# Will this change to a Trainium2 kernel pass its check?

The kernel runs 4 model parts in a row (lintf, samvit, mingru, tinystar) on the 8 cores of one Trainium2 chip. It is written with Tile and Bass and kept as a source tree under src/, which a build step joins into one file. The check builds it, runs it in the instruction-level simulator with the race detector on, and compares the outputs with a reference. The source before the change passes.

## The change

~~~diff
--- a/src/mingru/windows.py
+++ b/src/mingru/windows.py
@@ -26,5 +26,5 @@
     turned = bf16(p.bank[3])[:, 0 : 4 * N].rearrange("p (k r) -> p k r", k=4)
     piece = p.dve.after(m).tensor_copy(t("m.piece"), turned[:, :, 0 : C.SENT])
     low.free, twin.free, high.free, p.bank[3].free = y, s, c, piece
-    return piece, c
+    return piece
 
--- a/src/schedule.py
+++ b/src/schedule.py
@@ -17,7 +17,6 @@
 from src.samvit import plan as s_plan
 from src.samvit import scores as s_scores
 from src.tinystar import attend as t_attend
-from src.tinystar import keys as t_keys
 from src.tinystar import loads as t_loads
 from src.tinystar import mlp as t_mlp
 from src.tinystar import plan as t_plan
@@ -27,7 +26,7 @@
 def fill(p, core):
     m_own, m_late = m_loads.batches(p)
     vec, kn, vn, t_first, t_late = t_loads.batches(p, core)
-    for batches in (l_loads.batches(p), s_loads.batches(p, core), m_own, [vec, kn], m_late, t_first, [vn], t_late):
+    for batches in (l_loads.batches(p), s_loads.batches(p, core), m_own, m_late, [vec, kn], t_first, [vn], t_late):
         p.stream.add(batches)
 def run(tc, ins, outs):
     with ExitStack() as stack, tc.manual_schedule():
@@ -44,45 +43,43 @@
             p.stream.through("s.own", after=states.here)
             y = l_mlp.stage(p, l_mix.stage(p, k, states))
             rows = exchange.swap(p, "rows", t("l.pair")[:, 0, :], t("l.pair")[:, 1, :], y)
-            p.stream.through("s.down0", after=rows.here)
+            p.stream.through("s.up2", after=rows.here)
         with p.section("samvit"):
             s_attend.prepare(p)
             qk, v = s_attend.stage(p, side)
-            exchange.gather(p, "y0", p.gathered["y0"], t("l.pair")[:, 1, :], v)
             m_windows.prepare(p)
             mT = s_scores.stage(p, qk, v)
             heads = exchange.swap(p, "heads", t("s.other"), t("s.mT").rearrange("p j r -> p (j r)"), mT)
-            p.stream.through("m.gate", after=heads.here)
+            p.stream.through("m.wo", after=heads.here)
             s_mlp.early(p, mT)
             part = s_mlp.stage(p, heads)
             halves = exchange.scatter(p, "halves", t("s.halves"), t("s.part"), part, "R (m S j) c -> S (R m j) c", m=4, j=4)
-            p.stream.through("m.up", after=halves.here)
+            p.stream.through("m.gate", after=halves.here)
         with p.section("mingru"):
             m_scan.prepare(p)
-            piece, y1 = m_windows.stage(p, None)
+            piece = m_windows.stage(p, None)
             pieces = exchange.gather(p, "pieces", t("m.pieces"), t("m.piece").rearrange("p k r -> p (k r)"), piece)
-            p.stream.through("t.wv", after=pieces.here)
-            t_keys.turn(p, range(0, 8), (0, 1), t_keys.double(p))
-            warm.spin(p, 1, 7)
+            p.stream.through("m.up", after=pieces.here)
+            warm.spin(p, 1, 9)
             g = m_scan.stage(p, pieces)
             trail = exchange.scatter(p, "trail", t("m.gT"), t("m.g"), g)
-            exchange.gather(p, "y1", p.gathered["y1"], t("m.y1"), y1)
             p.stream.through("t.down", after=trail.here)
             m_mlp.early(p)
-            t_keys.turn(p, range(8, 12), (0, 1))
-            warm.spin(p, 1, 4)
+            warm.spin(p, 1, 6)
             m_mlp.stage(p, trail)
-        outputs.by_rank(p, p.outs[0], p.gathered["y0"])
-        outputs.by_fours(p, p.outs[1], p.gathered["y1"], 0, 16, 0)
         with p.section("tinystar"):
             t_query.prepare(p)
             q, kv = t_query.stage(p)
+            exchange.gather(p, "y0", p.gathered["y0"], t("l.pair")[:, 1, :], None)
+            exchange.gather(p, "y1", p.gathered["y1"], t("m.y1"), None)
             mT = t_attend.stage(p, q, *kv)
             h2 = t_mlp.project(p, mT)
             h2s = exchange.gather(p, "h2s", t("t.h2s"), t("t.h2T").rearrange("p k r -> p (k r)"), h2)
             exchange.gather(p, "y2", p.gathered["y2"], t("m.y2"), h2)
             shares = exchange.scatter(p, "shares", t("t.shares"), t("t.part"), t_mlp.stage(p, h2s), "R p (S c) -> S p R c")
             exchange.gather(p, "all", t("t.all"), t("t.y"), t_total.stage(p, shares))
+        outputs.by_rank(p, p.outs[0], p.gathered["y0"])
+        outputs.by_fours(p, p.outs[1], p.gathered["y1"], 0, 16, 0)
         outputs.by_fours(p, p.outs[2], p.gathered["y2"], 7, 3, 0)
         outputs.by_fours(p, p.outs[2], p.gathered["y2"], 0, 7, 3)
         nc.scalar.dma_start(out=p.outs[3], in_=t("t.all").rearrange("p s c -> p (s c)"))
--- a/src/tinystar/keys.py
+++ b/src/tinystar/keys.py
@@ -9,7 +9,8 @@
             src = t("t.kn")[:, b, 2 * i : 2 * i + 2, :].rearrange("p j e -> p (j e)")
             m = (lane if i == 2 else lane.quiet).transpose(dst[:, i * 128 : i * 128 + 128], src, t("ident"))
         out = t("t.kT")[:, b, :, :].rearrange("p i n -> p (i n)")
-        bank.free = p.dve.after(m).tensor_copy(out, dst) if n % 2 else p.act.after(m).copy(out, dst)
+        bank.free = p.act.after(m).copy(out, dst)
+    return bank.free
 def double(p):
     t = p.t
     return p.dve.tensor_copy(t("t.kn")[64:128, :, 5, :], t("t.kn")[0:64, :, 5, :])
--- a/src/tinystar/query.py
+++ b/src/tinystar/query.py
@@ -4,6 +4,7 @@
 from src.common.turn import bf16
 from src.common.vectors import JOINED, REPEATED, SIX, columns
 from src.tinystar import config as C
+from src.tinystar import keys
 B = C.SEQS
 def prepare(p):
     t, pool = p.t, p.pool
@@ -27,12 +28,15 @@
     return m, dst.rearrange("p (k r) -> p k r", k=6)
 def stage(p):
     t, cols = p.t, p.t("t.cols")
+    doubled = keys.double(p)
     x = t("m.y2")[:B, :]
     root = statistics(p, x, C.CHUNKS, t("stat"), t("mean"), t("root")[:, 0:1], C.EPS, None)
     xn = centred(p, t("t.xn")[:, 0:512], x, t("mean"), t("root")[:, 0:1], root)
+    old = keys.turn(p, range(0, 6), (4, 5), doubled)
     m, src = turned(p, t("t.xn")[:, 0:512], REPEATED, 0, xn)
     hT = affine(p, t("t.hT"), src, C.TILES_A, C.GAIN_A, C.BIAS_A, [m, p.cols_t])
     p.bank[0].free = hT
+    old = keys.turn(p, range(6, 12), (4, 5))
     q, qb = None, p.bank[1]
     for j in range(6):
         q = chain(p, qb.ap[:, j * B : j * B + B], cols_by(t("t.hT"), t("t.wq"), slice(j * 128, j * 128 + 128)), hT)
@@ -48,7 +52,8 @@
             dst, part = t("t.qq")[lo : lo + 64, :, first : first + 6], src[lo : lo + 64, :, :].rearrange("p k r -> p r k")
             marks.append(p.act.after(s, p.zeros).copy(dst, part) if src is swapped else p.dve.after(s, p.zeros).tensor_copy(dst, part))
     p.bank[0].free = marks
-    return marks, new_entries(p, hT)
+    k, v = new_entries(p, hT)
+    return marks, ([old, k], v)
 def new_entries(p, hT):
     t, rows = p.t, p.t("t.rows")
     kb, vb = p.bank[2], p.bank[3]
~~~

## Review

The diff moves the key transposes of src/tinystar/keys.py into stage of src/tinystar/query.py, on bank pair (4, 5), and moves gathers in src/schedule.py. This look at query.py asks which banks, tiles and waits stage and new_entries use around the moved calls, and what becomes of the returned marks.

~~~text
$ cat -n src/tinystar/query.py | sed -n '1,80p'
1	from src.common.isa import ALU, FN
2	from src.common.mm import bias_col, bias_row, chain, cols_by, rows_by
3	from src.common.norm import centred, statistics
4	from src.common.turn import bf16
5	from src.common.vectors import JOINED, REPEATED, SIX, columns
6	from src.tinystar import config as C
7	B = C.SEQS
8	def prepare(p):
9	    t, pool = p.t, p.pool
10	    parts = [(t("t.wide"), JOINED), (t("t.wide"), SIX), (t("t.tall"), [slice(0, 128)])]
11	    p.cols_t = columns(p, t("t.cols"), parts, 7, None, p.act)
12	    pool.tensor_copy(t("t.swap")[:, 0:64], t("ident")[:, 64:128])
13	    pool.tensor_copy(t("t.swap")[:, 64:128], t("ident")[:, 0:64])
14	    pool.tensor_copy(t("t.sel"), t("t.pick"))
15	    p.act.engine.preload_act_table(FN.Exp)
16	    p.zeros = [pool.memset(t("t.qq"), 0.0), pool.memset(t("t.pr")[:, :, 1, 320:384], 0.0)]
17	def affine(p, out, src, tiles, gain, bias, mark):
18	    four = p.t("t.cols")[:, tiles : tiles + 24].rearrange("p (k v) -> p k v", v=4)
19	    column = lambda v: four[:, :, v : v + 1].to_broadcast([128, 6, B])
20	    m = p.dve.after(mark).tensor_tensor(p.t("t.hf"), src, column(gain), ALU.mult)
21	    return p.dve.after(m).tensor_tensor(out, p.t("t.hf"), column(bias), ALU.add)
22	def turned(p, xn, tiles, bank, mark):
23	    dst = bf16(p.bank[bank])[:, 0 : 6 * B]
24	    for n, s in enumerate(tiles):
25	        lane = p.pe.after(mark, p.bank[bank].free)
26	        m = (lane if n == 5 else lane.quiet).transpose(dst[:, n * B : n * B + B], xn[:, s], p.t("ident")[:B, :B])
27	    return m, dst.rearrange("p (k r) -> p k r", k=6)
28	def stage(p):
29	    t, cols = p.t, p.t("t.cols")
30	    x = t("m.y2")[:B, :]
31	    root = statistics(p, x, C.CHUNKS, t("stat"), t("mean"), t("root")[:, 0:1], C.EPS, None)
32	    xn = centred(p, t("t.xn")[:, 0:512], x, t("mean"), t("root")[:, 0:1], root)
33	    m, src = turned(p, t("t.xn")[:, 0:512], REPEATED, 0, xn)
34	    hT = affine(p, t("t.hT"), src, C.TILES_A, C.GAIN_A, C.BIAS_A, [m, p.cols_t])
35	    p.bank[0].free = hT
36	    q, qb = None, p.bank[1]
37	    for j in range(6):
38	        q = chain(p, qb.ap[:, j * B : j * B + B], cols_by(t("t.hT"), t("t.wq"), slice(j * 128, j * 128 + 128)), hT)
39	    out = qb.ap[:, 0 : 6 * B].rearrange("p (k r) -> p k r", k=6)
40	    bias = cols[:, C.BIAS_Q : C.BIAS_Q + 6].rearrange("p (k a) -> p k a", a=1).to_broadcast([128, 6, B])
41	    q = p.dve.after(q).tensor_tensor(t("t.hf"), out, bias, ALU.add)
42	    q = p.dve.after(q).tensor_scalar(t("t.qT"), t("t.hf"), C.SCALE, None, ALU.mult)
43	    s = chain(p, p.bank[0].ap[:, 0 : 6 * B], [(t("t.swap"), t("t.qT").rearrange("p k r -> p (k r)"))], [q, p.bank[0].free])
44	    swapped = p.bank[0].ap[:, 0 : 6 * B].rearrange("p (k r) -> p k r", k=6)
45	    marks = []
46	    for lo, even, odd in ((0, t("t.qT"), swapped), (64, swapped, t("t.qT"))):
47	        for first, src in ((0, even), (6, odd)):
48	            dst, part = t("t.qq")[lo : lo + 64, :, first : first + 6], src[lo : lo + 64, :, :].rearrange("p k r -> p r k")
49	            marks.append(p.act.after(s, p.zeros).copy(dst, part) if src is swapped else p.dve.after(s, p.zeros).tensor_copy(dst, part))
50	    p.bank[0].free = marks
51	    return marks, new_entries(p, hT)
52	def new_entries(p, hT):
53	    t, rows = p.t, p.t("t.rows")
54	    kb, vb = p.bank[2], p.bank[3]
55	    wk = t("t.wk").rearrange("p k a e -> p k (a e)")
56	    k = chain(p, kb.ap[:, 0:B], cols_by(t("t.hT"), wk, slice(0, 128)) + [bias_col(p, rows, C.ROW_K, slice(0, 128), B)], hT)
57	    v = chain(p, vb.ap[:B, 0:64], rows_by(t("t.hT"), t("t.wv"), slice(0, 64)) + [bias_row(p, rows, C.ROW_V, slice(0, 64), B)])
58	    k = p.act.after(k).copy(t("t.kT")[64:128, :, 2, 64], kb.ap[64:128, 0:B])
59	    v = p.act.after(v).copy(t("t.vnew"), vb.ap[:B, 0:64])
60	    kb.free = vb.free = v
61	    return k, p.stream.move(t("t.vn")[64:65, :, 5, :], t("t.vnew"), v)
~~~

query.py 52-61 showed new_entries on banks 2 and 3, writing part of t.kT; its k chain waits on hT, its ACT copies on the PE chains, and its move on the v copy; the marks come back as a pair. Every after() call goes through a lane, so this asks how src/common/lanes.py, likely the home of lanes, turns marks, quiet and tokens into semaphore waits.

~~~text
$ cat -n src/common/lanes.py | sed -n '1,75p'
1	EPOCH = [0]
2	class Mark:
3	    def __init__(self, sem, count):
4	        self.sem, self.count, self.epoch = sem, count, EPOCH[0]
5	class Quiet:
6	    def __init__(self, lane):
7	        self.lane = lane
8	    def __getattr__(self, op):
9	        return lambda *args, **how: self.lane.issue(op, False, args, how)
10	class Lane:
11	    def __init__(self, name, engine, sem):
12	        self.name, self.engine, self.sem = name, engine, sem
13	        self.quiet = Quiet(self)
14	        self.begin()
15	    def begin(self):
16	        self.count, self.covered, self.seen, self.touched = 0, True, {}, {}
17	    def after(self, *marks):
18	        for m in marks:
19	            if isinstance(m, (list, tuple)):
20	                self.after(*m)
21	            elif m is not None and m.epoch == EPOCH[0] and self.seen.get(id(m.sem), 0) < m.count:
22	                self.engine.wait_ge(m.sem, m.count)
23	                self.seen[id(m.sem)] = m.count
24	        return self
25	    def issue(self, op, marked, args, how):
26	        for a in (*args, *how.values()):
27	            tensor = getattr(a, "tensor", None)
28	            if tensor is not None and tensor.name not in self.touched:
29	                self.touched[tensor.name] = a
30	        inst = getattr(self.engine, op)(*args, **how)
31	        self.covered = marked
32	        if not marked:
33	            return None
34	        inst.then_inc(self.sem, 1)
35	        self.count += 1
36	        return Mark(self.sem, self.count)
37	    def __getattr__(self, op):
38	        return lambda *args, **how: self.issue(op, True, args, how)
~~~

lanes.py 21 ignores marks of another EPOCH, and lines 26 to 29 record the first touched access of each tensor per lane, so ordering across sections rests elsewhere. This asks where EPOCH, touched and covered are used, and where section and exchange functions are defined.

~~~text
$ grep -rnE 'EPOCH|touched|\.covered|def (section|through|gather|scatter|swap|move|by_rank|by_fours|spin|turn|add|chain)|gathered|\.begin\(' src
src/tinystar/query.py:22:def turned(p, xn, tiles, bank, mark):
src/tinystar/keys.py:2:def turn(p, seqs, banks, ready=None):
src/schedule.py:38:        p.gathered = slots.gathered(p)
src/schedule.py:51:            exchange.gather(p, "y0", p.gathered["y0"], t("l.pair")[:, 1, :], v)
src/schedule.py:69:            exchange.gather(p, "y1", p.gathered["y1"], t("m.y1"), y1)
src/schedule.py:75:        outputs.by_rank(p, p.outs[0], p.gathered["y0"])
src/schedule.py:76:        outputs.by_fours(p, p.outs[1], p.gathered["y1"], 0, 16, 0)
src/schedule.py:83:            exchange.gather(p, "y2", p.gathered["y2"], t("m.y2"), h2)
src/schedule.py:86:        outputs.by_fours(p, p.outs[2], p.gathered["y2"], 7, 3, 0)
src/schedule.py:87:        outputs.by_fours(p, p.outs[2], p.gathered["y2"], 0, 7, 3)
src/common/mm.py:1:def chain(p, out, steps, ready=None, part=None):
src/common/slots.py:15:def gathered(p):
src/common/slots.py:16:    return {n: p.nc.dram_tensor("gathered_" + n, list(s), BF16)[:, :, :] for n, s in OUTPUTS.items()}
src/common/turn.py:4:def turn(p, src, banks, tiles, ready):
src/common/warm.py:1:def spin(p, bank, count, after=None):
src/common/outputs.py:1:def by_rank(p, out, gathered):
src/common/outputs.py:2:    p.nc.sync.dma_start(out=out.rearrange("(r p) f -> p r f", p=128), in_=gathered)
src/common/outputs.py:3:def by_fours(p, out, gathered, first, count, at):
src/common/outputs.py:5:    mine = gathered.rearrange("(m j) r f -> m j r f", j=4)
src/common/stream.py:11:        self.begin()
src/common/stream.py:14:    def add(self, batches):
src/common/stream.py:16:    def through(self, name, after=None):
src/common/stream.py:36:    def move(self, dst, src, ready):
src/common/lanes.py:1:EPOCH = [0]
src/common/lanes.py:4:        self.sem, self.count, self.epoch = sem, count, EPOCH[0]
src/common/lanes.py:14:        self.begin()
src/common/lanes.py:16:        self.count, self.covered, self.seen, self.touched = 0, True, {}, {}
src/common/lanes.py:21:            elif m is not None and m.epoch == EPOCH[0] and self.seen.get(id(m.sem), 0) < m.count:
src/common/lanes.py:28:            if tensor is not None and tensor.name not in self.touched:
src/common/lanes.py:29:                self.touched[tensor.name] = a
src/common/lanes.py:31:        self.covered = marked
src/common/exchange.py:20:def gather(p, name, every, mine, ready):
src/common/exchange.py:22:def scatter(p, name, out, mine, ready, pattern="R p S f -> S p R f", **sizes):
src/common/exchange.py:24:def swap(p, name, theirs, mine, ready):
src/common/program.py:3:from src.common.lanes import EPOCH, Lane
src/common/program.py:25:    def section(self, name):
src/common/program.py:27:        EPOCH[0] += 1
src/common/program.py:30:                lane.begin()
src/common/program.py:33:            self.stream.begin()
src/common/program.py:40:                assert lane.covered, f"{name}: the last instructions of {lane.name} raise nothing"
(41 lines in all)
~~~

The list named program.py 25 to 40 for sections, stream.py for through and move, exchange.py for gather. An assert at program.py line 40 demands that each lane ends raised. This asks what a section does on entry and exit with touched tensors and the semaphores.

~~~text
$ cat -n src/common/program.py | sed -n '1,75p'
1	from contextlib import contextmanager
2	from src.common.arena import Arena
3	from src.common.lanes import EPOCH, Lane
4	from src.common.stream import Stream
5	class Bank:
6	    def __init__(self, ap):
7	        self.ap, self.free = ap, None
8	class Program:
9	    def __init__(self, tc, ins, outs, plan, stack):
10	        self.tc, self.nc = tc, tc.nc
11	        nc = tc.nc
12	        self.ins = {k: v[tuple(slice(None) for _ in v.shape)] for k, v in ins.items()}
13	        self.outs = [v[:, :] for v in outs]
14	        engines = dict(pe=nc.tensor, act=nc.scalar, dve=nc.vector, pool=nc.gpsimd)
15	        self.lanes = {k: Lane(k, e, tc.alloc_semaphore("lane_" + k)) for k, e in engines.items()}
16	        self.pe, self.act, self.dve, self.pool = (self.lanes[k] for k in engines)
17	        self.arena = Arena(tc, plan, stack)
18	        self.pairs = self.arena.pairs
19	        self.bank = [Bank(self.pairs[i // 2][:, i % 2, :]) for i in range(8)]
20	        self.stream = Stream(self)
21	        self.entered = False
22	    def t(self, name):
23	        return self.arena.ap(name)
24	    @contextmanager
25	    def section(self, name):
26	        done = {}
27	        EPOCH[0] += 1
28	        with self.tc.tile_critical(name=name, done=done):
29	            for lane in self.lanes.values():
30	                lane.begin()
31	            for bank in self.bank:
32	                bank.free = None
33	            self.stream.begin()
34	            self.finished, self.foreign = {}, []
35	            yield
36	            self.stream.finish(done)
37	            for sem, count, ap in self.foreign:
38	                done.setdefault((sem, count), []).append(whole(ap))
39	            for lane in self.lanes.values():
40	                assert lane.covered, f"{name}: the last instructions of {lane.name} raise nothing"
41	                if lane.count:
42	                    late = [whole(a) for n, a in lane.touched.items() if n not in self.finished]
43	                    done.setdefault((lane.sem, lane.count), []).extend(late)
44	            for tensor, mark in self.finished.values():
45	                done.setdefault((mark.sem, mark.count), []).append(tensor)
46	    def finish(self, ap, mark):
47	        self.finished[ap.tensor.name] = (whole(ap), mark)
48	def whole(ap):
49	    t = ap.tensor
50	    return t[tuple(slice(None) for _ in t.shape)]
~~~

The same list placed the load stream in src/common/stream.py, lines 11 to 36; the diff reorders fill and changes four through names. This asks how add, through and move order transfers, which queue and waits they take, and what happens to batches named before or after another.

~~~text
$ cat -n src/common/stream.py | sed -n '1,60p'
1	from src.common.lanes import Mark
2	RING = 24
3	class Batch:
4	    def __init__(self, name, loads, queue="sync"):
5	        self.name, self.loads, self.queue = name, loads, queue
6	class Stream:
7	    def __init__(self, program):
8	        self.nc = program.nc
9	        self.ring = [program.tc.alloc_semaphore(f"load{i}") for i in range(RING)]
10	        self.order, self.issued = [], 0
11	        self.begin()
12	    def begin(self):
13	        self.count, self.live, self.done = [0] * RING, {}, []
14	    def add(self, batches):
15	        self.order += batches
16	    def through(self, name, after=None):
17	        if after is not None:
18	            self.nc.sync.wait_ge(after.sem, after.count)
19	        while True:
20	            batch = self.order.pop(0)
21	            self.issue(batch)
22	            if batch.name == name:
23	                return
24	    def issue(self, batch):
25	        slot = self.issued % RING
26	        self.issued += 1
27	        engine = getattr(self.nc, batch.queue)
28	        if self.count[slot]:
29	            engine.wait_ge(self.ring[slot], self.count[slot])
30	        for dst, src in batch.loads:
31	            engine.dma_start(out=dst, in_=src).then_inc(self.ring[slot], 16)
32	        self.count[slot] += 16 * len(batch.loads)
33	        mark = self.live[batch.name] = Mark(self.ring[slot], self.count[slot])
34	        self.done += [(mark, dst) for dst, _ in batch.loads]
35	        return mark
36	    def move(self, dst, src, ready):
37	        self.nc.scalar.wait_ge(ready.sem, ready.count)
38	        mark = self.issue(Batch("move", [(dst, src)], "scalar"))
39	        self.done.append((mark, src))
40	        return mark
41	    def mark(self, *names):
42	        return [self.live.get(n) for n in names]
43	    def finish(self, done):
44	        for mark, ap in self.done:
45	            t = ap.tensor
46	            done.setdefault((mark.sem, mark.count), []).append(t[tuple(slice(None) for _ in t.shape)])
~~~

The two files showed that a section passes tensors to Tile through done, and that through pops batches in fill order up to the named batch. The listed exchange.py has gather at line 20. Which lane or queue does it use, does it accept ready None, and is its source registered as touched or foreign?

~~~text
$ cat -n src/common/exchange.py | sed -n '1,50p'
1	from concourse.replica_groups import get_cc_xor_peer_info
2	from src.common.isa import GROUP
3	from src.common.lanes import Mark
4	CORES_PER_NODE = 128
5	class Sent:
6	    def __init__(self, here, there):
7	        self.here, self.there = here, there
8	def _semaphores(p, name):
9	    return [p.tc.alloc_semaphore(f"{name}_{end}", fresh=True) for end in ("in", "out")]
10	def _track(p, arrived, n, dst, sent, m, src):
11	    p.foreign += [(arrived, n, dst), (sent, m, src)]
12	    return Sent(Mark(sent, m), Mark(arrived, n))
13	def _broadcast(p, name, dst, src, ready, **how):
14	    arrived, sent = _semaphores(p, name)
15	    pool = p.pool.after(ready).engine
16	    if not p.entered:
17	        how["bir_kernel_barrier"], p.entered = GROUP, True
18	    trigger = pool.remote_dma_broadcast_einops(dst, src, remote_sem=arrived, local_sem=sent, **how)
19	    return _track(p, arrived, trigger.ins.remote_sem_inc(), dst, sent, pool.remote_dma_broadcast_local_sem_inc, src)
20	def gather(p, name, every, mine, ready):
21	    return _broadcast(p, name, every, mine, ready, repeat="R p f -> S p R f")
22	def scatter(p, name, out, mine, ready, pattern="R p S f -> S p R f", **sizes):
23	    return _broadcast(p, name, out, mine, ready, rearrange=pattern, sizes=sizes or None)
24	def swap(p, name, theirs, mine, ready):
25	    arrived, sent = _semaphores(p, name)
26	    pool = p.nc.gpsimd
27	    for arm in pool.switch_core_id(n=CORES_PER_NODE):
28	        peer = get_cc_xor_peer_info(arm.logical, 4)
29	        pool.wait_ge(ready.sem, ready.count)
30	        pool.remote_dma(theirs, mine, remote_sem=arrived, local_sem=sent, pid=peer.peer_pid, routing_id=peer.peer_routing_id, dma_engine_mask=peer.peer_dma_mask)
31	    n = bin(peer.peer_dma_mask).count("1")
32	    return _track(p, arrived, n, theirs, sent, n, mine)
~~~

The exchange lines decide when sources are read; where these sources lie is open. This asks for each plan entry and use of l.pair, m.y1, m.y2, t.kn, t.kT, t.vn and the Batch definitions, so that placement, lifetimes and load order can be compared.

~~~text
$ grep -rnE 'l\.pair|m\.y1|m\.y2|t\.kn|t\.kT|t\.vn|Batch\(|t_keys|keys\.' src
src/tinystar/query.py:30:    x = t("m.y2")[:B, :]
src/tinystar/query.py:58:    k = p.act.after(k).copy(t("t.kT")[64:128, :, 2, 64], kb.ap[64:128, 0:B])
src/tinystar/query.py:59:    v = p.act.after(v).copy(t("t.vnew"), vb.ap[:B, 0:64])
src/tinystar/query.py:61:    return k, p.stream.move(t("t.vn")[64:65, :, 5, :], t("t.vnew"), v)
src/tinystar/plan.py:16:        ("t.kn", (128, 12, 6, 64), BF16),
src/tinystar/plan.py:17:        ("t.vn", (128, 12, 6, 64), BF16),
src/tinystar/plan.py:18:        ("t.kT", (128, 12, 3, 128), BF16),
src/tinystar/plan.py:36:        ("t.vnew", (12, 64), BF16),
src/tinystar/loads.py:25:    plain = lambda name, src: Batch("t." + name, [(t("t." + name), i(src).rearrange("(k p) n -> p k n", p=128))])
src/tinystar/loads.py:29:        Batch("t.vec", wide_loads([i(n) for n in C.WIDE], t("t.wide")) + tall_loads([i(n) for n in C.TALL], t("t.tall")) + [
src/tinystar/loads.py:37:        Batch("t.kn", cache(p, core, "k", t("t.kn"))),
src/tinystar/loads.py:38:        Batch("t.vn", cache(p, core, "v", t("t.vn"))),
src/tinystar/loads.py:41:    first = [Batch("t.wq", split(t("t.wq"), "w_q")), Batch("t.wk", wk), Batch("t.wv", split(t("t.wv"), "w_v"))]
src/tinystar/loads.py:42:    return *own, first, [plain("wo", "w_o"), Batch("t.up", [(t("t.up"), tiled(i("w_up")))]), plain("down", "w_down")]
src/tinystar/attend.py:16:            m = (lane if last else lane.quiet).matmul(pair[out, half, 0:384], t("t.qq")[lo : lo + 64, b, :], t("t.kT")[lo : lo + 64, b, :, :].rearrange("p i n -> p (i n)"), start=True, stop=True)
src/tinystar/attend.py:43:            r = (lane if last else lane.quiet).matmul(out[rows, :], t("t.prT")[:n, g, j, rows], t("t.vn")[:n, b, j, :], start=j == 0, stop=j == 5)
src/tinystar/attend.py:68:            by_keys.append(weights(p, g + 1, marks[g + 1]))
src/tinystar/residual.py:10:        steps = [(t("ident")[:B, :B], t("m.y2")[:B, C.CHUNKS[c]]), bias_row(p, t("t.rows"), C.ROW_O, C.COLS[c], B)]
src/tinystar/keys.py:9:            src = t("t.kn")[:, b, 2 * i : 2 * i + 2, :].rearrange("p j e -> p (j e)")
src/tinystar/keys.py:11:        out = t("t.kT")[:, b, :, :].rearrange("p i n -> p (i n)")
src/tinystar/keys.py:15:    return p.dve.tensor_copy(t("t.kn")[64:128, :, 5, :], t("t.kn")[0:64, :, 5, :])
src/samvit/loads.py:7:    w = lambda name, src: Batch("s." + name, list(zip((t("s." + name)[:, 0:4, :], t("s." + name)[:, 4:6, :]), tiled(i(src), joined=True))))
src/samvit/loads.py:13:        Batch("s.vec", wide_loads([i(n) for n in C.WIDE], t("s.wide")) + tall_loads([i(n) for n in C.TALL], t("s.tall"))),
src/samvit/loads.py:14:        Batch("s.rows", wide_loads([i(n) for n in C.ROWS], t("s.rows"))),
src/samvit/loads.py:15:        Batch("s.hank", [(t("s.hank"), bass.AP(i("pos_bias").tensor, 384, [[1, 128], [1023, 6], [1, 128]]))]),
src/samvit/loads.py:19:        Batch("s.own", [(t("s.own"), pick(half))]),
src/samvit/loads.py:20:        Batch("s.far", [(t("s.far"), pick(1 - half))]),
src/samvit/loads.py:21:        *[Batch(f"s.up{c}", [(t("s.up")[:, 2 * c : 2 * c + 2, :], up[:, 2 * c : 2 * c + 2, :])]) for c in range(3)],
src/samvit/loads.py:22:        *[Batch(f"s.down{c}", [(t("s.down")[:, 6 * c : 6 * c + 6, :], down[:, 6 * c : 6 * c + 6, :])]) for c in range(2)],
src/samvit/attend.py:21:    m = p.dve.tensor_copy(t("s.x"), t("l.pair")[:, bass.ds(side, 1), :])
src/schedule.py:20:from src.tinystar import keys as t_keys
src/schedule.py:46:            rows = exchange.swap(p, "rows", t("l.pair")[:, 0, :], t("l.pair")[:, 1, :], y)
src/schedule.py:51:            exchange.gather(p, "y0", p.gathered["y0"], t("l.pair")[:, 1, :], v)
src/schedule.py:65:            t_keys.turn(p, range(0, 8), (0, 1), t_keys.double(p))
src/schedule.py:69:            exchange.gather(p, "y1", p.gathered["y1"], t("m.y1"), y1)
src/schedule.py:72:            t_keys.turn(p, range(8, 12), (0, 1))
src/schedule.py:83:            exchange.gather(p, "y2", p.gathered["y2"], t("m.y2"), h2)
src/common/slots.py:5:    ("l.pair", (128, 2, 512), BF16),
src/common/stream.py:38:        mark = self.issue(Batch("move", [(dst, src)], "scalar"))
src/mingru/windows.py:18:    y = p.dve.after(a).tensor_copy(t("m.y1")[:, 0:512], low.ap[:N, :])
(56 lines in all)
~~~

exchange.py 13 to 19 put gather on pool, accept ready None, and register destination and source as foreign; the plan grep placed t.kn in src/tinystar/plan.py and l.pair in src/common/slots.py. Open hazards: batches entering another section, reused bytes, banks 4 and 5. Which consumers wait on a stream mark?

~~~text
$ grep -rnE 'stream\.mark|\.mark\(|m\.(up|gate|wo|down|vec|rows)"|"(up|gate|wo|down|vec|rows)"|s\.down|s\.up|return .*(own|late|first)|pairs|Arena|def (cache|batches)' src
src/tinystar/mlp.py:12:        x1 = chain(p, out, rows_by(t("t.mT"), t("t.wo"), C.COLS[c]), [mT, p.stream.mark("t.wo")], part="next")
src/tinystar/mlp.py:13:    row = p.pairs[PAIR][:B, :, :].rearrange("p a f -> p (a f)")[:, 0:768]
src/tinystar/mlp.py:25:    hid = up_gelu(p, t("t.hid"), x, t("t.up"), t("t.cols"), C.BIAS_UP, (0, 1, 2), h2s.there, [p.stream.mark("t.up")] * 3, per_bank=1)
src/tinystar/mlp.py:28:        steps = [(t("t.sel"), t("t.x1")[:, C.COLS[c]]), bias_row(p, t("t.eighth"), C.ROW_DOWN, C.COLS[c], C.TOTAL)] + [(t("t.hid")[:, j, :], t("t.down")[:, j, C.COLS[c]], hid[j], p.stream.mark("t.down")) for j in range(3)]
src/tinystar/loads.py:6:def cache(p, core, name, tile):
src/tinystar/loads.py:22:def batches(p, core):
src/tinystar/loads.py:42:    return *own, first, [plain("wo", "w_o"), Batch("t.up", [(t("t.up"), tiled(i("w_up")))]), plain("down", "w_down")]
src/tinystar/attend.py:9:    t, pair = p.t, p.pairs[1 + g]
src/tinystar/attend.py:19:    return p.dve.after(m).tensor_reduce(p.t("t.top")[:, g : g + 1], p.pairs[1 + g][:, :, 0:384], XY, ALU.max, negate=True)
src/tinystar/attend.py:21:    t, pair = p.t, p.pairs[1 + g]
src/tinystar/residual.py:6:    return [p.pairs[PAIR][:rows, 0, :], p.pairs[PAIR][:rows, 1, 0:256]]
src/samvit/mlp.py:11:    return [p.pairs[pair][:, 0, :], p.pairs[pair][:, 1, 0:256]]
src/samvit/mlp.py:23:        x1 = chain(p, out, [(other[:, k, :], t("s.far")[:, k, C.COLS[c]]) for k in range(3)], [heads.there, p.stream.mark("s.far")], part="next")
src/samvit/mlp.py:27:    row = p.pairs[RESIDUAL][:, :, :].rearrange("p a f -> p (a f)")[:, 0:768]
src/samvit/mlp.py:47:    hid = up_gelu(p, t("s.hid"), t("s.h2T"), t("s.up"), t("s.cols"), C.BIAS_UP, (0, 1, 6, 7), h2, [p.stream.mark("s.up0", "s.up1", "s.up2")] * 3)
src/samvit/mlp.py:50:        steps += [(t("s.hid")[:, j, :], t("s.down")[:, j, C.COLS[c]], hid[j], p.stream.mark(f"s.down{j // 6}")) for j in range(12)]
src/samvit/plan.py:18:        ("s.up", (128, 6, 1536), BF16),
src/samvit/plan.py:19:        ("s.down", (128, 12, 768), BF16),
src/samvit/loads.py:5:def batches(p, core):
src/samvit/loads.py:21:        *[Batch(f"s.up{c}", [(t("s.up")[:, 2 * c : 2 * c + 2, :], up[:, 2 * c : 2 * c + 2, :])]) for c in range(3)],
src/samvit/loads.py:22:        *[Batch(f"s.down{c}", [(t("s.down")[:, 6 * c : 6 * c + 6, :], down[:, 6 * c : 6 * c + 6, :])]) for c in range(2)],
src/schedule.py:46:            rows = exchange.swap(p, "rows", t("l.pair")[:, 0, :], t("l.pair")[:, 1, :], y)
src/schedule.py:47:            p.stream.through("s.down0", after=rows.here)
src/schedule.py:55:            p.stream.through("m.gate", after=heads.here)
src/schedule.py:59:            p.stream.through("m.up", after=halves.here)
src/common/arena.py:34:class Arena:
src/common/arena.py:43:        self.pairs = [stack.enter_context(nc.psum_tensor(f"pair{i}", [128, 2, 512], F32)) for i in range(4)]
src/common/program.py:2:from src.common.arena import Arena
src/common/program.py:17:        self.arena = Arena(tc, plan, stack)
src/common/program.py:18:        self.pairs = self.arena.pairs
src/common/program.py:19:        self.bank = [Bank(self.pairs[i // 2][:, i % 2, :]) for i in range(8)]
src/mingru/mlp.py:15:    chain(p, residual(p), [(t("m.order"), t("m.y1")[:, 0:512]), bias_row(p, t("m.rows"), 0, ALL, C.ROWS)], p.bank[RESIDUAL].free, part="first")
src/mingru/mlp.py:18:    x1 = chain(p, residual(p), rows_by(t("m.gT"), t("m.wo"), ALL), [trail.there, p.stream.mark("m.wo")], part="next")
src/mingru/mlp.py:27:        for b, w in ((gb, t("m.gate")), (ub, t("m.up"))):
src/mingru/mlp.py:30:                m = chain(p, p.bank[b].ap[:, n * rows : n * rows + rows], [(w[:, k, j * 128 : j * 128 + 128], t("m.h2T")[:, k, :]) for k in range(4)], [h2, p.stream.mark("m.gate", "m.up"), p.bank[b].free])
src/mingru/mlp.py:35:    steps = [(t("m.hid")[:, j, :], t("m.down")[:, j, :], hid[j // 4], p.stream.mark("m.down")) for j in range(12)]
src/mingru/plan.py:6:        ("m.vec", (2, 128), BF16),
src/mingru/plan.py:8:        ("m.rows", (1, 512), BF16),
src/mingru/plan.py:18:        ("m.wo", (128, 8, 512), BF16),
src/mingru/plan.py:21:        ("m.gate", (128, 4, 1536), BF16),
(62 lines in all)
~~~

The earlier list named src/common/slots.py line 5 as the home of l.pair, whose reader the diff moves two sections later; m.y1 is likely there too. Does slots.py give l.pair and m.y1 bytes of their own, or bytes that later tiles may share?

~~~text
$ cat -n src/common/slots.py | sed -n '1,40p'
1	from src.common.arena import pack
2	from src.common.isa import BF16
3	PLAN = pack("recv", 0, ("l_attend", "t_sum"), [
4	    ("l.states", (128, 8, 260), BF16),
5	    ("l.pair", (128, 2, 512), BF16),
6	    ("s.other", (128, 384), BF16),
7	    ("s.halves", (128, 768), BF16),
8	    ("m.pieces", (128, 8, 192), BF16),
9	    ("m.gT", (128, 8, 40), BF16),
10	    ("t.h2s", (128, 8, 72), BF16),
11	    ("t.shares", (96, 8, 96), BF16),
12	    ("t.all", (96, 8, 96), BF16),
13	])
14	OUTPUTS = {"y0": (128, 8, 512), "y1": (64, 8, 768), "y2": (40, 8, 512)}
15	def gathered(p):
16	    return {n: p.nc.dram_tensor("gathered_" + n, list(s), BF16)[:, :, :] for n, s in OUTPUTS.items()}
~~~

The earlier plan hits placed t.kn, t.vn and t.kT at lines 16 to 18 of src/tinystar/plan.py, and program.py 17 hands the plan to an Arena. At which bytes are these tiles put, and do they meet l.pair or m.y1?

~~~text
$ cat -n src/tinystar/plan.py | sed -n '1,60p'
1	from src.common.arena import pack
2	from src.common.isa import BF16, F32
3	FIRST, A, M, S = "l_attend", "t_attend", "t_mlp", "t_sum"
4	PLAN = [
5	    *pack("const", 12192, (FIRST, S), [
6	        ("t.wide", (4, 768), BF16),
7	        ("t.tall", (9, 128), BF16),
8	        ("t.cols", (128, 58), F32),
9	        ("t.rows", (4, 768), BF16),
10	        ("t.eighth", (2, 768), BF16),
11	        ("t.pick", (12, 96), F32),
12	        ("t.sel", (12, 96), BF16),
13	        ("t.swap", (128, 128), BF16),
14	    ]),
15	    *pack("w4", 0, (FIRST, A), [
16	        ("t.kn", (128, 12, 6, 64), BF16),
17	        ("t.vn", (128, 12, 6, 64), BF16),
18	        ("t.kT", (128, 12, 3, 128), BF16),
19	    ]),
20	    *pack("w1", 36864, ("s_attend", A), [
21	        ("t.wq", (128, 6, 768), BF16),
22	        ("t.wk", (128, 6, 2, 64), BF16),
23	        ("t.wv", (128, 6, 64), BF16),
24	    ]),
25	    *pack("w2", 20480, ("m_scan", S), [
26	        ("t.wo", (128, 6, 768), BF16),
27	        ("t.up", (128, 6, 384), BF16),
28	        ("t.down", (128, 3, 768), BF16),
29	    ]),
30	    *pack("act", 2048, (A, S), [
31	        ("t.xn", (12, 768), BF16),
32	        ("t.hT", (128, 6, 12), BF16),
33	        ("t.hf", (128, 6, 12), F32),
34	        ("t.qT", (128, 6, 12), BF16),
35	        ("t.qq", (128, 12, 32), BF16),
36	        ("t.vnew", (12, 64), BF16),
37	        ("t.top", (128, 3), F32),
38	        ("t.tot", (128, 3, 2), F32),
39	        ("t.inv", (128, 3), F32),
40	        ("t.mix", (128, 3, 64), BF16),
41	        ("t.mT", (128, 6, 12), BF16),
42	        ("t.h2T", (128, 6, 12), BF16),
43	        ("t.x1", (12, 768), BF16),
44	        ("t.hid", (128, 3, 96), BF16),
45	    ]),
46	    *pack("w2", 0, (A, S), [
47	        ("t.pr", (128, 3, 2, 384), BF16),
48	        ("t.prT", (128, 3, 6, 128), BF16),
49	    ]),
50	    *pack("w2", 9216, (M, S), [
51	        ("t.part", (96, 768), BF16),
52	        ("t.y", (96, 96), BF16),
53	        ("t.sum", (96, 96), F32),
54	    ]),
55	]
~~~

slots.py line 3 keeps l.pair from l_attend to t_sum, and tinystar/plan.py line 15 keeps t.kn from FIRST to A; m.y1 was not in slots.py. In src/mingru/plan.py, which the grep named, which pool, offset and phases hold m.y1, given that the act tiles of tinystar start at 2048?

~~~text
$ cat -n src/mingru/plan.py | sed -n '1,60p'
1	from src.common.arena import pack
2	from src.common.isa import BF16, F32
3	FIRST, A, G, M, T = "l_attend", "m_scan", "m_gates", "m_mlp", "t_attend"
4	PLAN = [
5	    *pack("const", 8608, (FIRST, M), [
6	        ("m.vec", (2, 128), BF16),
7	        ("m.cols", (128, 3), F32),
8	        ("m.rows", (1, 512), BF16),
9	        ("m.ga", (64, 512), BF16),
10	        ("m.gm", (40, 512), BF16),
11	        ("m.fold", (128, 64), BF16),
12	        ("m.order", (64, 40), BF16),
13	    ]),
14	    *pack("w3", 0, (FIRST, M), [
15	        ("m.wy", (128, 4, 128), BF16),
16	        ("m.wu", (128, 4, 128), BF16),
17	        ("m.wf", (128, 4, 128), BF16),
18	        ("m.wo", (128, 8, 512), BF16),
19	    ]),
20	    *pack("w1", 0, ("s_attend", M), [
21	        ("m.gate", (128, 4, 1536), BF16),
22	        ("m.up", (128, 4, 1536), BF16),
23	        ("m.down", (128, 12, 512), BF16),
24	    ]),
25	    *pack("act", 0, (A, T), [("m.y1", (64, 768), BF16)]),
26	    *pack("act", 2048, (A, M), [
27	        ("m.total", (64, 2), F32),
28	        ("m.junk", (64, 512), BF16),
29	        ("m.xn", (64, 512), BF16),
30	        ("m.piece", (128, 4, 48), BF16),
31	    ]),
32	    *pack("act", 5120, (A, M), [
33	        ("m.th", (128, 320), F32),
34	        ("m.keep", (128, 320), F32),
35	        ("m.feed", (128, 320), F32),
36	        ("m.trail", (128, 320), F32),
37	        ("m.side", (128, 320), F32),
38	        ("m.g", (128, 8, 40), BF16),
39	    ]),
40	    *pack("act", 12288, (A, T), [
41	        ("m.xn2", (40, 512), BF16),
42	        ("m.h2T", (128, 4, 40), BF16),
43	        ("m.sg", (128, 12, 40), F32),
44	        ("m.hid", (128, 12, 40), BF16),
45	        ("m.y2", (40, 512), BF16),
46	    ]),
47	]
~~~

mingru/plan.py line 25 keeps m.y1 at act 0 through t_attend; its 1536 bytes per partition end below the 2048 of tinystar/plan.py line 30, so no overlap with those tiles. Two orders stay open: warm.spin on bank 1 no longer follows keys.turn, and attend must wait before reusing banks 4 and 5. Which PE waits guard them?

~~~text
$ grep -rnE '\.pe\b|def \w+\(p, (g|q|bank|seqs)|twin|scores\(|bank = |def spin|quiet\.matmul' src
src/tinystar/query.py:25:        lane = p.pe.after(mark, p.bank[bank].free)
src/tinystar/attend.py:8:def scores(p, g, q, k):
src/tinystar/attend.py:14:            lane = p.pe.after(q, k, p.bank[2 + 2 * g].free, p.bank[3 + 2 * g].free)
src/tinystar/attend.py:18:def highest(p, g, m):
src/tinystar/attend.py:20:def raised(p, g, top):
src/tinystar/attend.py:26:def weights(p, g, m):
src/tinystar/attend.py:27:    t, bank = p.t, p.bank[g % 2]
src/tinystar/attend.py:30:        lane = p.pe.after(m, bank.free)
src/tinystar/attend.py:35:def values(p, g, m, v):
src/tinystar/attend.py:41:            lane = p.pe.after(m, v if j == 5 else None, p.bank[MIX].free)
src/tinystar/attend.py:46:    t, bank = p.t, p.bank[0]
src/tinystar/attend.py:52:        lane = p.pe.after(d, bank.free)
src/tinystar/attend.py:59:def stage(p, q, k, v):
src/tinystar/attend.py:61:    raw = [scores(p, g, q, k) for g in groups]
src/tinystar/keys.py:2:def turn(p, seqs, banks, ready=None):
src/tinystar/keys.py:5:        bank = p.bank[banks[n % len(banks)]]
src/tinystar/keys.py:8:            lane = p.pe.after(ready, bank.free)
src/samvit/scores.py:5:def scores(p, par, qk):
src/samvit/scores.py:6:    t, lo, bank = p.t, par * 64, p.bank[(EVEN, ODD)[par]]
src/samvit/scores.py:8:        lane = p.pe.after(qk)
src/samvit/scores.py:12:    t, bank = p.t, p.bank[(EVEN, ODD)[par]]
src/samvit/scores.py:27:    t, lo, bank = p.t, par * 64, p.bank[par]
src/samvit/scores.py:30:        lane = p.pe.after(marks[j], bank.free)
src/samvit/scores.py:38:def stage(p, qk, v):
src/samvit/scores.py:40:    raw = [scores(p, par, qk) for par in range(2)]
src/samvit/scores.py:45:            lane = p.pe.after(turned[par], v, p.bank[MIX].free)
src/common/mm.py:4:        lane = p.pe.after(ready, marks)
src/common/turn.py:11:            lane = p.pe.after(ready, p.bank[b].free)
src/common/warm.py:1:def spin(p, bank, count, after=None):
src/common/warm.py:6:        lane = p.pe.after(after, p.bank[bank].free)
src/common/vectors.py:28:        lane_ = p.pe.after(ready, p.ident_ready, p.bank[bank].free)
src/common/gelu.py:7:        bank = p.bank[ring[(g // per_bank) % len(ring)]]
src/common/gelu.py:11:                lane = p.pe.after(ready, landed[g // per_bank], bank.free)
src/common/program.py:16:        self.pe, self.act, self.dve, self.pool = (self.lanes[k] for k in engines)
src/common/program.py:19:        self.bank = [Bank(self.pairs[i // 2][:, i % 2, :]) for i in range(8)]
src/mingru/windows.py:14:    low, twin, high = p.bank[0], p.bank[1], p.bank[2]
src/mingru/windows.py:16:    b = chain(p, twin.ap[:N, :], [(fold, src[:, 0:512])])
src/mingru/windows.py:20:    s = p.act.after(b).activation(t("m.junk"), twin.ap[:N, :], FN.Square, accum_out=total)
src/mingru/windows.py:28:    low.free, twin.free, high.free, p.bank[3].free = y, s, c, piece
src/lintf/mix.py:10:    t, bank = p.t, p.bank[5]
(47 lines in all)
~~~

The grep answered both: attend.py line 14 waits on q, k and both bank frees, and warm.py line 6 waits on the bank's free mark. Still open is the same-engine overwrite of t.kT: query.py line 58 waits on its PE chain alone, not on the copies of keys.turn. Does the race detector accept ACT order for that pair?

## Verdict

1. The change moves keys.turn into the tinystar section, puts its copies on ACT, moves the y0 and y1 gathers and shifts the loads.
2. Gathers: slots.py line 3 holds l.pair to t_sum. mingru/plan.py line 25 holds m.y1 at act 0 through t_attend; 64 x 768 BF16 takes 1536 bytes per partition, below 2048 where tinystar/plan.py line 30 starts. No overlap was found there.
3. Loads: samvit/mlp.py line 50 asks for the s.down marks, mingru/mlp.py lines 18, 30 and 35 for those of m.wo, m.gate, m.up and m.down. stream.py line 13 clears the marks at section entry, so a batch issued in an earlier section gives None at line 42, and its order rests on the done of that section.
4. Banks: keys.py line 8, warm.py line 6 and attend.py line 14 wait on the bank's free mark. PSUM order across section entry was not read and stays open, with little weight.
5. Weightiest: t.kT. The section boundary formerly separated the copies of keys.turn from query.py line 58, which overwrites column 64 of tile 2. Now both are ACT writes in one section. Line 58 waits on the k chain, which waits on hT (line 56); lanes.py lines 17 to 36 add no wait of their own. Transposes wait for earlier copies through bank.free, but the last copy out of each of banks 4 and 5 has no such wait before line 58. [old, k] guards the reader, not this overwrite.
6. Lines 21 and 42, on DVE, each wait on the DVE mark of the line before, so engine order likely does not suffice. The detector's rule was not read: open, weighed as a race.

Forecast: data race.

## The check

~~~text
tile_stack_lintf_samvit_mingru_tinystar.py: 45 modules, 1434 lines
E   concourse.bass_interp.WorkerRaceCondition: Worker process crashed during simulation: 1 (exit code 1), 2 (exit code 1), 3 (exit code 1), 4 (exit code 1), 5 (exit code 1), 6 (exit code 1), 7 (exit code 1), 8 (exit code 1)
E   Worker 1 raised bass_rust.RaceCondition: Single-core race (core 0)
E   WRITE(timed_kernel/t.kT_2129) without proper synchronization with prior op WRITE(timed_kernel/t.kT_2129) which is Activation instruction #91, but this WRITE is only synchronized with Activation instructions through #90.
E   Prior Instruction I-2204 : ACT TensorCopy wait:S[lane_pe]>=108 out=[dt.bfloat16@timed_kernel/t.kT_2129_set+3840:[[4608, 128], [1, 384]]] in=[dt.bfloat16@pair2_set:[[2048, 128], [1, 384]]]  update:S[lane_act]++1 layer=timed_kernel
E   Current Instruction I-2278 : ACT TensorCopy wait:S[lane_pe]>=117 out=[dt.bfloat16@timed_kernel/t.kT_2129_set+295232:[[4608, 64], [384, 12]]] in=[dt.float32@pair1_set+65536:[[1024, 64], [1, 12]]]  update:S[lane_act]++1 layer=timed_kernel
E   Prior WRITE AP: PhysicalAccessPattern(ap=[[4608, 128], [1, 384]], offset=3840, dtype=dt.bfloat16, dynamic_ap_info=None, memref='timed_kernel/t.kT_2129', memsetref='timed_kernel/t.kT_2129_set', shape_register=None, bass_ap=None)
E   Current WRITE AP: PhysicalAccessPattern(ap=[[4608, 64], [384, 12]], offset=295232, dtype=dt.bfloat16, dynamic_ap_info=None, memref='timed_kernel/t.kT_2129', memsetref='timed_kernel/t.kT_2129_set', shape_register=None, bass_ap=None)
E   Shadow view of prior WRITE:1124
E   Shadow view of current WRITE:1193
E   Prior Instruction Traceback:
E     File "test_sim_stack_lintf_samvit_mingru_tinystar.py", line 1161, in test_tile_stack_lintf_samvit_mingru_tinystar
E       _rtest()
E     File "test_sim_stack_lintf_samvit_mingru_tinystar.py", line 867, in test_tile_stack_lintf_samvit_mingru_tinystar
E       _ret = tile_stack_lintf_samvit_mingru_tinystar_kernel(tc, ins, outs)
E     File "src/main.py:16, in tile_stack_lintf_samvit_mingru_tinystar_kernel
E       schedule__run(tc, ins, outs)
E     File "src/schedule.py:72, in schedule__run
E       q, kv = tinystar_query__stage(p)
E     File "src/tinystar/query.py:39, in tinystar_query__stage
E       old = tinystar_keys__turn(p, range(6, 12), (4, 5))
E     File "src/tinystar/keys.py:12, in tinystar_keys__turn
E       bank.free = p.act.after(m).copy(out, dst)
E     File "src/common/lanes.py:38, in <lambda>
E       return lambda *args, **how: self.issue(op, True, args, how)
E     File "src/common/lanes.py:30, in issue
E       inst = getattr(self.engine, op)(*args, **how)
E   Current Instruction Traceback:
E     File "test_sim_stack_lintf_samvit_mingru_tinystar.py", line 1161, in test_tile_stack_lintf_samvit_mingru_tinystar
E       _rtest()
E     File "test_sim_stack_lintf_samvit_mingru_tinystar.py", line 867, in test_tile_stack_lintf_samvit_mingru_tinystar
E       _ret = tile_stack_lintf_samvit_mingru_tinystar_kernel(tc, ins, outs)
E     File "src/main.py:16, in tile_stack_lintf_samvit_mingru_tinystar_kernel
E       schedule__run(tc, ins, outs)
E     File "src/schedule.py:72, in schedule__run
E       q, kv = tinystar_query__stage(p)
E     File "src/tinystar/query.py:55, in tinystar_query__stage
E       k, v = tinystar_query__new_entries(p, hT)
E     File "src/tinystar/query.py:63, in tinystar_query__new_entries
E       k = p.act.after(k).copy(t("t.kT")[64:128, :, 2, 64], kb.ap[64:128, 0:tinystar_query__B])
E     File "src/common/lanes.py:38, in <lambda>
...
E     File "src/common/lanes.py:30, in issue
E       inst = getattr(self.engine, op)(*args, **how)
E   caused by RuntimeError: in instruction I-2278: OpDebugInfo(OpDebugInfoData { op_name: None, tensorizer_id: None, filename: Some("tile_stack_lintf_samvit_mingru_tinystar.py"), lineno: Some(94), bass_funcname: Some("common_lanes__Lane.issue"), kernel_name: Some("test_tile_stack_lintf_samvit_mingru_tinystar:timed_kernel"), 
E   (The other workers' errors are in this exception's `raised`, and on stderr.)
1 failed
~~~

## Finding the cause

The run answered the open question: the detector does not accept ACT order for two writes of t.kT, and names query.py's write of the new key after a copy of keys.turn. Is a wait on the old mark, ahead of that write, enough for the check to pass?

The message names two ACT writes of t.kT: instruction I-2204, the copy in keys.py line 12 called from stage for sequences 6 to 11, and I-2278, the copy of the new key in new_entries. The later write is synchronized with Activation instructions through #90, while the copy is #91. Offset 3840 is 10 x 384, so #91 is the copy of sequence 10; sequence 11 is copied after it. new_entries waits on the PE mark k alone, and the chain behind it waits on hT, not on the last copies. The change moved keys.turn into the same section and returned old only to the reader, so the section boundary no longer orders the two writes. Passing old to new_entries and waiting for it restores the order, since its count covers the earlier copies on ACT.

~~~diff
--- a/src/tinystar/query.py
+++ b/src/tinystar/query.py
@@ -52,15 +52,15 @@
             dst, part = t("t.qq")[lo : lo + 64, :, first : first + 6], src[lo : lo + 64, :, :].rearrange("p k r -> p r k")
             marks.append(p.act.after(s, p.zeros).copy(dst, part) if src is swapped else p.dve.after(s, p.zeros).tensor_copy(dst, part))
     p.bank[0].free = marks
-    k, v = new_entries(p, hT)
+    k, v = new_entries(p, hT, old)
     return marks, ([old, k], v)
-def new_entries(p, hT):
+def new_entries(p, hT, old):
     t, rows = p.t, p.t("t.rows")
     kb, vb = p.bank[2], p.bank[3]
     wk = t("t.wk").rearrange("p k a e -> p k (a e)")
     k = chain(p, kb.ap[:, 0:B], cols_by(t("t.hT"), wk, slice(0, 128)) + [bias_col(p, rows, C.ROW_K, slice(0, 128), B)], hT)
     v = chain(p, vb.ap[:B, 0:64], rows_by(t("t.hT"), t("t.wv"), slice(0, 64)) + [bias_row(p, rows, C.ROW_V, slice(0, 64), B)])
-    k = p.act.after(k).copy(t("t.kT")[64:128, :, 2, 64], kb.ap[64:128, 0:B])
+    k = p.act.after(k, old).copy(t("t.kT")[64:128, :, 2, 64], kb.ap[64:128, 0:B])
     v = p.act.after(v).copy(t("t.vnew"), vb.ap[:B, 0:64])
     kb.free = vb.free = v
     return k, p.stream.move(t("t.vn")[64:65, :, 5, :], t("t.vnew"), v)
~~~

The check likely passes: the new key's write then waits on lane_act at the count of the last key copy, and that copy stands ahead of it on ACT, so no cycle of waits arises. A further race behind the reported one is possible but was not seen.

~~~text
tile_stack_lintf_samvit_mingru_tinystar.py: 45 modules, 1434 lines
Relative error of output 0 in the simulator: 2.730e-03
Relative error of output 1 in the simulator: 4.127e-03
Relative error of output 2 in the simulator: 5.113e-03
Relative error of output 3 in the simulator: 6.109e-03
1 passed
~~~

The fix was run again with one part left out at a time (lines of the changed kernel):
- src/tinystar/query.py:55: needed; without it: E   TypeError: tinystar_query__new_entries() missing 1 required positional argument: 'old'
- src/tinystar/query.py:57: needed; without it: E   TypeError: tinystar_query__new_entries() takes 2 positional arguments but 3 were given
- src/tinystar/query.py:63: needed; without it: E   concourse.bass_interp.WorkerRaceCondition: Worker process crashed during simulation: 1 (exit code 1), 2 (exit code 1), 3 (exit code 1), 4 (exit code 1), 5 (exit code 1), 6 (exit code 1), 7 (exit c

## Why

The change moves keys.turn from the mingru section into stage of src/tinystar/query.py and puts all its copies into t.kT on ACT. In new_entries, ACT then overwrites part of t.kT after waiting on the PE mark k alone; old went only to the reader. The race detector raised RaceCondition on two such writes: the copy of sequence 10 was Activation instruction #91, while the later write was synchronized only through #90. With act.after(k, old) the check passed; with line 63 of query.py left out, WorkerRaceCondition returned, in output cut off before any tensor name. In these runs, overlapping ACT writes of t.kT in one section failed where no wait covered the earlier one and held where the later one waited for it; before the change, keys.turn and new_entries stood in separate sections.

Read before the verdict: src/tinystar/query.py:1-80, src/common/lanes.py:1-75, src/common/program.py:1-75, src/common/stream.py:1-60, src/common/exchange.py:1-50, src/common/slots.py:1-40, src/tinystar/plan.py:1-60, src/mingru/plan.py:1-60.
